# Will this change to a Trainium2 kernel pass its check?

The kernel runs 4 model parts in a row (lintf, samvit, mingru, tinystar) on the 8 cores of one Trainium2 chip. It is written with Tile and Bass and kept as a source tree under src/, which a build step joins into one file. The check builds it, runs it in the instruction-level simulator with the race detector on, and compares the outputs with a reference. The source before the change passes.

## The change

~~~diff
--- a/src/common/exchange.py
+++ b/src/common/exchange.py
@@ -5,7 +5,7 @@
 POOL = mybir.EngineType.Pool
 BUFFERS = {
     "state": ("lin_parts",),
-    "window": ("sam_other",),
+    "kv": ("sam_k", "sam_v"),
     "hidden_in": ("sam_hh",),
     "sums": ("sam_recv",),
     "normed": ("min_h",),
--- a/src/common/project.py
+++ b/src/common/project.py
@@ -1,11 +1,11 @@
 from src.common import mm, vectors
 from src.common.arena import bank
 from src.common.kit import P
-def project(k, s, b, w, x, kts, mts, n, bias, residual=None, ready=None, late=False, first=0):
-    out, ms = bank(k, b, [P, mts, n]), range(first, first + mts)
-    mms = [vectors.bias_mm(k, out[:, m - first, :], bias, m, n) for m in ms]
-    rest = [(out[:, m - first, :], *residual(m)) for m in ms] if residual else []
-    product = list(mm.features(lambda m: out[:, m - first, :], w, x, range(kts), ms, ready))
+def project(k, s, b, w, x, kts, mts, n, bias, residual=None, ready=None, late=False):
+    out = bank(k, b, [P, mts, n])
+    mms = [vectors.bias_mm(k, out[:, m, :], bias, m, n) for m in range(mts)]
+    rest = [(out[:, m, :], *residual(m)) for m in range(mts)] if residual else []
+    product = list(mm.features(lambda m: out[:, m, :], w, x, range(kts), range(mts), ready))
     return out, mm.chain(s.pe, mms + (product + rest if late else rest + product))
 def split_sum(k, s, tag, out, b, after):
     m = s.act.copy(k.t[f"{tag}_x2b"][:], out, after=after)
--- a/src/lintf/query.py
+++ b/src/lintf/query.py
@@ -12,6 +12,6 @@
     m = mm.chain(s.pe, mms)
     flat = "p a b -> p (a b)"
     elu1(k, s, q[:].rearrange(flat), out.rearrange(flat), k.t["lin_min"][:], [m], (0, 256, 512))
-    mm.idle(k, s, 6, plan.REST[1]["num"])
+    mm.idle(k, s, 3, plan.REST[1]["num"])
     s.holds(h, q, k.t["lin_min"], k.t["vec_lintf"], k.t["ident"], k.slot_of["lin_wq"], k.banks[plan.Q])
 
--- a/src/samvit/attention.py
+++ b/src/samvit/attention.py
@@ -9,7 +9,7 @@
     at = slice(PER * g, PER * g + PER)
     out = bank(k, plan.S[g], [P, PER, P])
     mms = [(out[:, i, :], k.t["sam_rev"][:], pb[:, PER * g + i]) for i in range(PER)]
-    mms += [(out[:, i, :], q[:, PER * g + i, :], keys[:, PER * g + i, :]) for i in range(PER)]
+    mms += [(out[:, i, :], q[:, PER * g + i, :], keys[:, :, PER * g + i, :]) for i in range(PER)]
     m = mm.chain(s.pe, mms)
     m = s.dve.tensor_reduce(mx[:, at], out, X, OP.max, negate=True, after=[m])
     for i in range(PER):
--- a/src/samvit/loads.py
+++ b/src/samvit/loads.py
@@ -1,6 +1,6 @@
 from src.common.stream import cols, rows
 def loads(ins):
-    for w in "qkv":
+    for w in "kvq":
         yield [("sam_w" + w, cols(ins["samvit_w_" + w]))]
     yield [("sam_wo", cols(ins["samvit_w_o"]))]
     for i in range(2):
--- a/src/samvit/plan.py
+++ b/src/samvit/plan.py
@@ -3,7 +3,8 @@
     ("const", "sam_rev", [P, P], BF),
     ("odd", "sam_pb", [P, 6, 2, 64], BF),
     ("odd", "sam_h", [P, 6, 64], BF),
-    ("recv", "sam_other", [P, 6, 64], BF),
+    ("recv", "sam_k", [P, 2, 6, 64], BF),
+    ("recv", "sam_v", [P, 768], BF),
     ("odd", "sam_q", [P, 6, P], BF),
     ("odd", "sam_mx", [P, 6], F32),
     ("odd", "sam_p", [P, 6, P], BF),
@@ -15,25 +16,22 @@
     ("odd", "sam_send", [P, 6, 64], BF, "sam_mix"),
     ("odd", "sam_x2", [P, 6, 64], F32),
     ("odd", "sam_a_c", [P, 4, 64], F32, "sam_x2"),
-    ("odd", "sam_all", [P, 6, P], BF, "sam_x2"),
     ("odd", "sam_x2b", [P, 6, 64], BF),
     ("odd", "sam_a_sq", [P, 4, 64], BF, "sam_x2b"),
     ("odd", "sam_sq", [P, 6, 64], BF),
-    ("odd", "sam_y", [P, 6, 64], BF),
-    ("odd", "sam_v", [P, 768], BF, "sam_sq"),
     ("odd", "sam_c", [P, 6, 64], F32),
     ("odd", "sam_a_t", [P, 6, 64], F32, "sam_c"),
     ("odd", "sam_own", [P, 6, 64], F32, "sam_c"),
-    ("odd", "sam_k", [P, 6, P], BF, "sam_c"),
     ("odd", "sam_rstd", [P, 64], F32),
     ("odd", "sam_a_rstd", [P, 64], F32, "sam_rstd"),
-    ("odd", "min_xt", [P, 4, 320], BF, "sam_p"),
+    ("odd", "min_xt", [P, 4, 320], BF, "sam_x2"),
     ("recv", "sam_hh", [P, 2, 6, 64], BF),
     ("recv", "sam_recv", [P, 6, 64], BF),
+    ("odd", "sam_y", [P, 6, 64], BF),
     ("odd", "sam_rows", [64, 768], BF, "sam_q"),
-    ("odd", "lin_rows0", [64, 512], BF, "sam_rinv"),
+    ("odd", "lin_rows0", [64, 512], BF, "sam_pt"),
 ]
-NORM_A, Q, K, V = (4, 5), 5, (6, 7), (4, 3)
+NORM_A, K, V, Q = (4, 5), 6, (7, 4), 5
 S, PT, DEN, MIX = (6, 7), (4, 5), 0, 1
 OUT, NORM_M = 2, (3, 0)
 MLP, ROWS = (4, 5, 6, 7, 1), 2
--- a/src/samvit/project_in.py
+++ b/src/samvit/project_in.py
@@ -5,26 +5,21 @@
 from src.samvit.config import EPS, FOLD, KT, N, SCALE, WIDTH
 def normed(k, s):
     y, h = k.t["lin_y1"], k.t["sam_h"]
-    norm.feature_norm(k, s, "sam_a", y[:], y[:], h, FOLD, WIDTH, EPS, "samvit_g_a", "samvit_b_a", plan.NORM_A, (None, None), idle=(3, 5, plan.K[0]))
+    norm.feature_norm(k, s, "sam_a", y[:], y[:], h, FOLD, WIDTH, EPS, "samvit_g_a", "samvit_b_a", plan.NORM_A, (None, None), idle=(3, 5, plan.K))
     s.holds(y, h, *(k.t["sam_a_" + n] for n in ("sq", "c", "t", "rstd")), k.t["ones"], k.t[EPS], k.t["cols_samvit"])
-def own_half(k, s):
-    s.pool.tensor_copy(k.t["sam_all"][:, :, 0:N], k.t["sam_h"][:])
-    s.holds(k.t["sam_h"], k.t["sam_all"])
 def keys_values(k, s):
-    h, keys, v, wv = k.t["sam_all"], k.t["sam_k"], k.t["sam_v"], k.w["sam_wv"]
-    ready = s.dve.tensor_copy(h[:, :, N:P], k.t["sam_other"][:])
-    for g in range(2):
-        at = slice(3 * g, 3 * g + 3)
-        w = mm.column_blocks([k.w["sam_wk"]], KT)
-        out, m = project.project(k, s, plan.K[g], w, lambda kt: h[:, kt, :], KT, 3, P, "samvit_b_k", ready=lambda kt: [ready], first=3 * g)
-        s.act.copy(keys[:, at, :], out, after=[m], last=[k.banks[plan.K[g]]])
+    h, k_all, v_all, wv = k.t["sam_h"], k.t["sam_k"], k.t["sam_v"], k.w["sam_wv"]
+    out, m = project.project(k, s, plan.K, mm.column_blocks([k.w["sam_wk"]], KT), lambda kt: h[:, kt, :], KT, KT, N, "samvit_b_k")
+    s.act.copy(k_all[:, 0], out, after=[m], last=[k.banks[plan.K]])
+    marks = []
     for g in range(2):
         b, at = plan.V[g], slice(g * 384, g * 384 + 384)
-        out = bank(k, b, [P, 384])
-        mms = [vectors.bias_row_mm(k, out[:, c * P : (c + 1) * P], "samvit_b_v", 3 * g + c, P) for c in range(3)]
+        out = bank(k, b, [N, 384])
+        mms = [vectors.bias_row_mm(k, out[:, c * P : (c + 1) * P], "samvit_b_v", 3 * g + c, N) for c in range(3)]
         m = mm.chain(s.pe, mms + [(out, h[:, kt, :], wv[:, kt, at]) for kt in range(KT)])
-        (s.dve.tensor_copy, s.act.copy)[g](v[:, at], out, after=[m], last=[k.banks[b]])
-    s.holds(h, keys, v, k.t["sam_other"], k.t["ident"], k.t["vec_samvit"], k.slot_of["sam_wk"], k.slot_of["sam_wv"])
+        marks.append((s.dve.tensor_copy, s.act.copy)[g](v_all[0:N, at], out, after=[m]))
+    s.holds(h, k_all, v_all, k.t["ident"], k.t["vec_samvit"], k.slot_of["sam_wk"], k.slot_of["sam_wv"], *(k.banks[b] for b in plan.V))
+    return marks
 def queries(k, s):
     h, q = k.t["sam_h"], k.t["sam_q"]
     out, m = project.project(k, s, plan.Q, mm.column_blocks([k.w["sam_wq"]], KT), lambda kt: h[:, kt, :], KT, KT, N, "samvit_b_q")
--- a/src/schedule.py
+++ b/src/schedule.py
@@ -87,18 +87,17 @@
 def samvit(k, take):
     with section(k, "sam_norm") as s:
         project_in.normed(k, s)
-    exchange.pair_swap(k, "window", [(k.t["sam_other"][:], k.t["sam_h"][:])])
+    with section(k, "sam_kv") as s:
+        project_in.keys_values(k, s)
+    exchange.pair_swap(k, "kv", [(k.t["sam_k"][:, 1], k.t["sam_k"][:, 0]), (k.t["sam_v"][64:128, :], k.t["sam_v"][0:64, :])])
     take(4)
     with section(k, "sam_q") as s:
-        project_in.own_half(k, s)
         project_in.queries(k, s)
         rows.to_rows(k, s, k.t["lin_y1"], k.t["lin_rows1"][:], lin_plan.REST[1]["rows"])
         s.holds(k.t["lin_rows1"], k.t["lin_y1"])
     outputs.send(k, "y0", 1)
     vectors.load(k, "tinystar", k.pool)
     first_half_mixed(k)
-    with section(k, "sam_kv") as s:
-        project_in.keys_values(k, s)
     with section(k, "sam_attention") as s:
         sam_second.attend(k, s, sam_attention.run(k, s))
     exchange.pair_swap(k, "hidden_in", [(k.t["sam_hh"][:, 1], k.t["sam_hh"][:, 0])])
~~~

## Review

Nothing is printed yet beyond the diff, which replaces the exchanged tile sam_other by two receive tiles, sam_k and sam_v, in BUFFERS of src/common/exchange.py. Where does src/ define pair_swap and BUFFERS, and which lines still use sam_other, sam_all, sam_k, sam_v, plan.K, plan.V or plan.Q?

~~~text
$ grep -rnE 'pair_swap|BUFFERS|sam_other|sam_all|sam_k|sam_v|plan\.[KVQ]\b|"window"|"recv"|"odd"|own_half' src
src/tinystar/queries.py:14:    out, m = project.project(k, s, plan.Q, w, lambda kt: h[:, kt, :], KT, KT, N, "tinystar_b_q", ready=lambda kt: [ready[kt]])
src/tinystar/queries.py:15:    mq = s.dve.tensor_scalar_mul(qs[:], out, SCALE, after=[m], last=[k.banks[plan.Q]])
src/tinystar/plan.py:9:    ("odd", "tin_a_sq", [P, 4, 12], BF),
src/tinystar/plan.py:10:    ("odd", "tin_a_c", [P, 4, 12], F32),
src/tinystar/plan.py:11:    ("odd", "tin_a_t", [P, 6, 12], F32),
src/tinystar/plan.py:12:    ("odd", "tin_a_rstd", [P, 12], F32),
src/tinystar/plan.py:13:    ("odd", "tin_h", [P, 6, 12], BF),
src/tinystar/plan.py:14:    ("odd", "tin_qs", [P, 6, 12], BF),
src/tinystar/plan.py:15:    ("odd", "tin_m1", [P, 144], F32),
src/tinystar/plan.py:16:    ("odd", "tin_m2", [P, 144], F32),
src/tinystar/plan.py:17:    ("odd", "tin_m3", [P, 144], BF),
src/tinystar/plan.py:18:    ("odd", "tin_m", [72, 2], F32),
src/tinystar/plan.py:19:    ("odd", "tin_d", [72, 2, 72], BF),
src/tinystar/plan.py:20:    ("odd", "tin_p", [P, 7, 144], BF),
src/tinystar/plan.py:21:    ("odd", "tin_rinv", [P, 144], F32),
src/tinystar/plan.py:22:    ("odd", "tin_mix", [P, 6, 12], BF),
src/tinystar/plan.py:23:    ("odd", "tin_tmp", [P, 6, 6], BF),
src/tinystar/plan.py:24:    ("odd", "tin_x2", [P, 6, 12], F32),
src/tinystar/plan.py:25:    ("odd", "tin_x2b", [P, 6, 12], BF),
src/tinystar/plan.py:26:    ("odd", "tin_sq", [P, 6, 12], BF),
src/tinystar/plan.py:27:    ("odd", "tin_c", [P, 6, 12], F32),
src/tinystar/plan.py:28:    ("odd", "tin_t", [P, 6, 12], F32),
src/tinystar/plan.py:29:    ("odd", "tin_rstd", [P, 12], F32),
src/tinystar/plan.py:30:    ("odd", "tin_hn", [P, 6, 12], BF),
src/tinystar/plan.py:31:    ("recv", "tin_hh", [P, 8, 72], BF),
src/tinystar/plan.py:32:    ("odd", "tin_hid", [P, 3, 96], BF),
src/tinystar/plan.py:33:    ("odd", "tin_part", [P, 8, 72], BF),
src/tinystar/plan.py:34:    ("recv", "tin_parts", [P, 8, 72], BF),
src/tinystar/plan.py:35:    ("odd", "tin_y", [P, 6, 12], BF),
src/tinystar/plan.py:36:    ("recv", "tin_rows", [96, 768], BF),
src/samvit/project_in.py:8:    norm.feature_norm(k, s, "sam_a", y[:], y[:], h, FOLD, WIDTH, EPS, "samvit_g_a", "samvit_b_a", plan.NORM_A, (None, None), idle=(3, 5, plan.K[0]))
src/samvit/project_in.py:10:def own_half(k, s):
src/samvit/project_in.py:11:    s.pool.tensor_copy(k.t["sam_all"][:, :, 0:N], k.t["sam_h"][:])
src/samvit/project_in.py:12:    s.holds(k.t["sam_h"], k.t["sam_all"])
src/samvit/project_in.py:14:    h, keys, v, wv = k.t["sam_all"], k.t["sam_k"], k.t["sam_v"], k.w["sam_wv"]
src/samvit/project_in.py:15:    ready = s.dve.tensor_copy(h[:, :, N:P], k.t["sam_other"][:])
src/samvit/project_in.py:19:        out, m = project.project(k, s, plan.K[g], w, lambda kt: h[:, kt, :], KT, 3, P, "samvit_b_k", ready=lambda kt: [ready], first=3 * g)
src/samvit/project_in.py:20:        s.act.copy(keys[:, at, :], out, after=[m], last=[k.banks[plan.K[g]]])
src/samvit/project_in.py:22:        b, at = plan.V[g], slice(g * 384, g * 384 + 384)
src/samvit/project_in.py:27:    s.holds(h, keys, v, k.t["sam_other"], k.t["ident"], k.t["vec_samvit"], k.slot_of["sam_wk"], k.slot_of["sam_wv"])
(99 lines in all)
~~~

The lines that came back show sam_other, sam_all, sam_k and sam_v used in src/samvit/project_in.py, but the listing was cut before any definition of pair_swap or BUFFERS; that remains open. How does src/common/exchange.py, the file with the diff's BUFFERS hunk, guard the send and receive of each swapped pair?

~~~text
$ cat -n src/common/exchange.py | sed -n '1,75p'
1	from contextlib import contextmanager
2	from concourse import mybir
3	from concourse.replica_groups import get_hbm_peer
4	from src.common.plan import GROUPS
5	POOL = mybir.EngineType.Pool
6	BUFFERS = {
7	    "state": ("lin_parts",),
8	    "window": ("sam_other",),
9	    "hidden_in": ("sam_hh",),
10	    "sums": ("sam_recv",),
11	    "normed": ("min_h",),
12	    "x": ("min_x",),
13	    "z": ("min_z",),
14	    "step": ("tin_hh",),
15	    "step_sums": ("tin_parts",),
16	    "y3": ("tin_rows",),
17	}
18	@contextmanager
19	def opened(k, gathers):
20	    outs = [k.t[n][:] for names in BUFFERS.values() for n in names] + [g[:, :] for g in gathers.values()]
21	    names = [*BUFFERS, *gathers]
22	    with k.tc.collective(replica_groups=GROUPS, sems=len(names), shared_outs=outs) as cc:
23	        k.cc, k.cc_sem = cc, dict(zip(names, cc.sems))
24	        yield
25	def all_gather(k, name, dst, src, pattern):
26	    inc = k.cc.remote_dma_broadcast_einops(dst, src, remote_sem=k.cc_sem[name], repeat=pattern)
27	    k.cc.wait_inc(k.cc_sem[name], inc, acquire=[dst])
28	def all_to_all(k, name, dst, src, pattern):
29	    inc = k.cc.remote_dma_broadcast_einops(dst, src, remote_sem=k.cc_sem[name], rearrange=pattern)
30	    k.cc.wait_inc(k.cc_sem[name], inc, acquire=[dst])
31	def pair_swap(k, name, moves):
32	    sem = k.cc_sem[name]
33	    for arm in k.tc.SwitchCoreId([POOL], n=128):
34	        to = get_hbm_peer(arm.pa)
35	        for dst, src in moves:
36	            k.cc.remote_dma(dst, src, remote_sem=sem, pid=to.peer_pid, routing_id=to.peer_routing_id, dma_engine_mask=to.peer_dma_mask)
37	    k.cc.wait_inc(sem, 16 * len(moves), acquire=[dst for dst, _ in moves])
~~~

Lines 31-37 show pair_swap issuing each move with one semaphore and waiting for 16 times the number of moves, acquiring the destinations; lines 20-23 share whole BUFFERS tiles. Where does src/common/arena.py, imported for bank in the diff's project.py hunk, place recv and odd tiles and banks, and what does the alias field do?

~~~text
$ cat -n src/common/arena.py | sed -n '1,60p'
1	from contextlib import contextmanager
2	from src.common.kit import BF, F32, P
3	PRIVATE = ("const", "recv", "keys")
4	SHARED = ("even", "odd")
5	SLOT = 4608
6	def size_of(shape, dtype):
7	    n = 4 if dtype == F32 else 2
8	    for s in shape[1:]:
9	        n *= s
10	    return (n + 31) // 32 * 32
11	def layout(plans, slots):
12	    end = {r: 0 for r in PRIVATE + SHARED}
13	    spots = {}
14	    for plan in plans:
15	        at = {r: end[r] if r in PRIVATE else 0 for r in end}
16	        for region, name, shape, dtype, *over in plan:
17	            assert name not in spots, name
18	            if over:
19	                spots[name] = spots[over[0]]
20	                continue
21	            spots[name] = (region, at[region])
22	            at[region] += size_of(shape, dtype)
23	        for r in end:
24	            end[r] = max(end[r], at[r])
25	    base, total = {}, slots * SLOT * 2
26	    for r in PRIVATE + SHARED:
27	        base[r], total = total, total + end[r]
28	    return {name: base[region] + at for name, (region, at) in spots.items()}, total
29	def check_apart(plans, spots, apart):
30	    size = {name: size_of(shape, dtype) for plan in plans for _, name, shape, dtype, *_ in plan}
31	    for ones, others in apart:
32	        for a in ones:
33	            for b in others:
34	                assert spots[a] + size[a] <= spots[b] or spots[b] + size[b] <= spots[a], (a, b)
35	@contextmanager
36	def placed(k, plans, slots, apart=()):
37	    nc = k.nc
38	    spots, total = layout(plans, slots)
39	    check_apart(plans, spots, apart)
40	    with nc.sbuf_tensor("arena", [P, total // 2], BF) as arena:
41	        base = nc.lookup_mloc(arena).addr
42	        for plan in plans:
43	            for _, name, shape, dtype, *_ in plan:
44	                k.t[name] = nc.alloc_sbuf_tensor_at(name, list(shape), dtype, offset=base + spots[name])
45	        k.slots = [nc.alloc_sbuf_tensor_at(f"slot{i}", [P, SLOT], BF, offset=base + i * SLOT * 2) for i in range(slots)]
46	        k.banks = [nc.alloc_psum_tensor(f"bank{i}", [P, 512], F32) for i in range(8)]
47	        yield
48	def bank(k, i, shape, dtype=F32, base=0):
49	    n = 1
50	    for s in shape[1:]:
51	        n *= s
52	    ap = k.banks[i][:, :]
53	    if dtype == BF:
54	        ap = ap.bitcast(BF)
55	    ap = ap[base : base + shape[0], 0:n]
56	    if len(shape) == 3:
57	        ap = ap.rearrange("p (a b) -> p a b", a=shape[1])
58	    return ap
~~~

The lines of src/common/exchange.py show the swap and its single wait, but not what stands ahead of it on the Pool engine. In src/schedule.py, the last file of the diff, what runs before and after samvit's swaps, and where do first_half_mixed and take place work relative to them?

~~~text
$ cat -n src/schedule.py | sed -n '20,99p'
20	from src.samvit import project_in
21	from src.samvit import second as sam_second
22	from src.tinystar import attention as tin_attention
23	from src.tinystar import keys as tin_keys
24	from src.tinystar import loads as tin_loads
25	from src.tinystar import plan as tin_plan
26	from src.tinystar import queries
27	from src.tinystar import second as tin_second
28	SLOTS = 16
29	FLAT = "p a b -> p (a b)"
30	ORDER = [*range(16), 0, 6, 7, 8, 9, 10, 11, 12, 13, 1, 2]
31	PLANS = (consts.PLAN, vectors.PLAN, lin_plan.TENSORS, sam_plan.TENSORS, min_plan.TENSORS, tin_plan.TENSORS)
32	def run(tc, ins, outs):
33	    with ExitStack() as es:
34	        k = Kit(tc, ins, outs)
35	        es.enter_context(arena.placed(k, PLANS, SLOTS, min_plan.APART))
36	        k.gathers = outputs.gathers(k)
37	        es.enter_context(exchange.opened(k, k.gathers))
38	        es.enter_context(tc.manual_schedule())
39	        groups = [*lin_loads.loads(ins), *sam_loads.loads(ins), *min_loads.loads(ins), *tin_loads.loads(ins)]
40	        groups[16:16] = [tin_loads.past(ins, "k"), tin_loads.past(ins, "v")]
41	        take = Stream(k, groups, ORDER).take
42	        pid = setup.first(k, take)
43	        take(3)
44	        sam_bias.load(k, k.sp, pid)
45	        setup.zeros(k)
46	        lintf(k, take)
47	        samvit(k, take)
48	        mingru(k, take)
49	        tinystar(k, take)
50	def lintf(k, take):
51	    with section(k, "lin_in") as s:
52	        state.run(k, s, norm_in.run(k, s, norm_in.stats(k, s)))
53	    exchange.all_gather(k, "state", k.t["lin_parts"][:], k.t["lin_part"][:].rearrange(FLAT), "R p c -> S p R c")
54	    take(6, sent="lin_part")
55	    vectors.load(k, "samvit", k.pool)
56	    vectors.load(k, "mingru", k.pool)
57	    with section(k, "lin_q") as s:
58	        query.run(k, s)
59	    with section(k, "cols_lintf") as s:
60	        vectors.columns(k, s, "lintf", 2)
61	    with section(k, "lin_attend1") as s:
62	        x2 = lin_second.output(k, s, 1, mix.mixed(k, s, 1, mix.state(k, s)))
63	        ready = lin_second.normed(k, s, 1, *x2)
64	        tables.use(k, "gelu")
65	        ring = Ring(*lin_plan.REST[1]["ring"])
66	        lin_second.down(k, s, ring, 1, x2[0], lin_second.up(k, s, ring, ready))
67	    tables.use(k, "ln_exp")
68	    with section(k, "cols_samvit") as s:
69	        vectors.columns(k, s, "samvit", 3)
70	def first_half_mixed(k):
71	    with section(k, "lin_mixed0") as s:
72	        mix.mixed(k, s, 0)
73	def first_half_output(k):
74	    with section(k, "lin_output0") as s:
75	        lin_second.output(k, s, 0, None)
76	def first_half_norm(k):
77	    with section(k, "lin_norm0") as s:
78	        lin_second.normed(k, s, 0, None, None)
79	def first_half_mlp(k):
80	    with section(k, "lin_mlp0") as s:
81	        ring = Ring(*lin_plan.REST[0]["ring"])
82	        marks = lin_second.up(k, s, ring)
83	        tables.use(k, "ln_exp")
84	        m = lin_second.down(k, s, ring, 0, None, marks)
85	        rows.to_rows(k, s, k.t["lin_y0"], k.t["lin_rows0"][:], lin_plan.REST[0]["rows"], [m])
86	        s.holds(k.t["lin_rows0"])
87	def samvit(k, take):
88	    with section(k, "sam_norm") as s:
89	        project_in.normed(k, s)
90	    exchange.pair_swap(k, "window", [(k.t["sam_other"][:], k.t["sam_h"][:])])
91	    take(4)
92	    with section(k, "sam_q") as s:
93	        project_in.own_half(k, s)
94	        project_in.queries(k, s)
95	        rows.to_rows(k, s, k.t["lin_y1"], k.t["lin_rows1"][:], lin_plan.REST[1]["rows"])
96	        s.holds(k.t["lin_rows1"], k.t["lin_y1"])
97	    outputs.send(k, "y0", 1)
98	    vectors.load(k, "tinystar", k.pool)
99	    first_half_mixed(k)
~~~

The arena lines show that an over field puts a tile at another tile's address and that odd plans restart at zero, while recv tiles are private; schedule.py lines 87-99 were cut at first_half_mixed. Which consumers follow in src/schedule.py after line 99?

~~~text
$ cat -n src/schedule.py | sed -n '99,170p'
99	    first_half_mixed(k)
100	    with section(k, "sam_kv") as s:
101	        project_in.keys_values(k, s)
102	    with section(k, "sam_attention") as s:
103	        sam_second.attend(k, s, sam_attention.run(k, s))
104	    exchange.pair_swap(k, "hidden_in", [(k.t["sam_hh"][:, 1], k.t["sam_hh"][:, 0])])
105	    take(6)
106	    first_half_output(k)
107	    tables.use(k, "gelu")
108	    with section(k, "sam_mlp") as s:
109	        sam_second.mlp(k, s)
110	    exchange.pair_swap(k, "sums", [(k.t["sam_recv"][:], k.t["sam_send"][:])])
111	    with section(k, "tin_pair_keys") as s:
112	        tin_keys.pair_keys(k, s)
113	    tables.use(k, "ln_exp")
114	    with section(k, "min_cols") as s:
115	        vectors.columns(k, s, "mingru", 0)
116	    with section(k, "min_gain") as s:
117	        stats.fold_gain(k, s)
118	def mingru(k, take):
119	    with section(k, "sam_finish") as s:
120	        stats.normed(k, s, sam_second.finish(k, s, 4))
121	    exchange.all_gather(k, "normed", k.t["min_h"][:], k.t["min_sh"][:].rearrange(FLAT), "R p c -> S p R c")
122	    exchange.all_gather(k, "x", k.t["min_x"][:], k.t["sam_y"][:, 0:4, :].rearrange(FLAT), "R p c -> S p R c")
123	    take(1, arrived="min_h")
124	    first_half_norm(k)
125	    tables.use(k, "silu")
126	    with section(k, "sam_rows") as s:
127	        rows.to_rows(k, s, k.t["sam_y"], k.t["sam_rows"][:], sam_plan.ROWS)
128	        s.holds(k.t["sam_y"], k.t["sam_rows"], k.t["ident"])
129	    with section(k, "tin_cols") as s:
130	        vectors.columns(k, s, "tinystar", 1)
131	    with section(k, "tin_turn") as s:
132	        tin_keys.turn(k, s, range(6))
133	    with section(k, "min_gates") as s:
134	        gates.run(k, s)
135	    tables.use(k, "gelu")
136	    exchange.all_to_all(k, "z", k.t["min_z"][:], k.t["min_zs"][:].rearrange(FLAT), "R p (S c) -> S p R c")
137	    take(4, sent="min_zs")
138	    with section(k, "min_own") as s:
139	        own.run(k, s)
140	    first_half_mlp(k)
141	    outputs.send(k, "y1")
142	    outputs.send(k, "y0", 0)
143	    with section(k, "tin_pair_values") as s:
144	        tin_keys.pair_values(k, s)
145	    take(2)
146	    outputs.store(k, "y1")
147	    outputs.store(k, "y0")
148	    with section(k, "min_attend") as s:
149	        min_second.attend(k, s)
150	    with section(k, "min_mlp") as s:
151	        min_second.mlp(k, s)
152	    tables.use(k, "ln_exp")
153	def tinystar(k, take):
154	    with section(k, "tin_attention") as s:
155	        ready = queries.normed(k, s)
156	        q = queries.spread_heads(k, s, ready)
157	        mk, mv = queries.new_key_value(k, s)
158	        p = tin_attention.probabilities(k, s, tin_attention.maxima(k, s, q, mk))
159	        tin_second.attend(k, s, tin_attention.values(k, s, p, mv))
160	    tables.use(k, "gelu")
161	    exchange.all_gather(k, "step", k.t["tin_hh"][:], k.t["tin_hn"][:].rearrange(FLAT), "R p c -> S p R c")
162	    with section(k, "min_rows") as s:
163	        rows.to_rows(k, s, k.t["min_y"], k.t["min_rows"][:], min_plan.ROWS)
164	        s.holds(k.t["min_y"], k.t["min_rows"], k.t["ident"])
165	    outputs.send(k, "y2")
166	    with section(k, "tin_mlp") as s:
167	        tin_second.mlp(k, s)
168	    exchange.all_to_all(k, "step_sums", k.t["tin_parts"][:], k.t["tin_part"][:].rearrange(FLAT), "R p (S c) -> S p R c")
169	    outputs.store(k, "y2")
170	    with section(k, "tin_finish") as s:
~~~

The arena lines show placement depends on each plan's list order, sizes and alias field, so the moved sam_y, min_xt and lin_rows0 need the full list. What are all the tiles, shapes and aliases in src/samvit/plan.py, the plan file of the diff, and which bank numbers does it set?

~~~text
$ cat -n src/samvit/plan.py | sed -n '1,50p'
1	from src.common.kit import BF, F32, P
2	TENSORS = [
3	    ("const", "sam_rev", [P, P], BF),
4	    ("odd", "sam_pb", [P, 6, 2, 64], BF),
5	    ("odd", "sam_h", [P, 6, 64], BF),
6	    ("recv", "sam_other", [P, 6, 64], BF),
7	    ("odd", "sam_q", [P, 6, P], BF),
8	    ("odd", "sam_mx", [P, 6], F32),
9	    ("odd", "sam_p", [P, 6, P], BF),
10	    ("odd", "sam_pt", [P, 6, P], BF),
11	    ("odd", "sam_hid", [P, 12, P], BF, "sam_p"),
12	    ("odd", "sam_rinv", [P, 6, 64], F32),
13	    ("odd", "sam_t", [P, 6, 64], F32, "sam_rinv"),
14	    ("odd", "sam_mix", [P, 6, 64], BF),
15	    ("odd", "sam_send", [P, 6, 64], BF, "sam_mix"),
16	    ("odd", "sam_x2", [P, 6, 64], F32),
17	    ("odd", "sam_a_c", [P, 4, 64], F32, "sam_x2"),
18	    ("odd", "sam_all", [P, 6, P], BF, "sam_x2"),
19	    ("odd", "sam_x2b", [P, 6, 64], BF),
20	    ("odd", "sam_a_sq", [P, 4, 64], BF, "sam_x2b"),
21	    ("odd", "sam_sq", [P, 6, 64], BF),
22	    ("odd", "sam_y", [P, 6, 64], BF),
23	    ("odd", "sam_v", [P, 768], BF, "sam_sq"),
24	    ("odd", "sam_c", [P, 6, 64], F32),
25	    ("odd", "sam_a_t", [P, 6, 64], F32, "sam_c"),
26	    ("odd", "sam_own", [P, 6, 64], F32, "sam_c"),
27	    ("odd", "sam_k", [P, 6, P], BF, "sam_c"),
28	    ("odd", "sam_rstd", [P, 64], F32),
29	    ("odd", "sam_a_rstd", [P, 64], F32, "sam_rstd"),
30	    ("odd", "min_xt", [P, 4, 320], BF, "sam_p"),
31	    ("recv", "sam_hh", [P, 2, 6, 64], BF),
32	    ("recv", "sam_recv", [P, 6, 64], BF),
33	    ("odd", "sam_rows", [64, 768], BF, "sam_q"),
34	    ("odd", "lin_rows0", [64, 512], BF, "sam_rinv"),
35	]
36	NORM_A, Q, K, V = (4, 5), 5, (6, 7), (4, 3)
37	S, PT, DEN, MIX = (6, 7), (4, 5), 0, 1
38	OUT, NORM_M = 2, (3, 0)
39	MLP, ROWS = (4, 5, 6, 7, 1), 2
~~~

The arena and exchange lines leave open how the readers of sam_k, sam_v and sam_hh wait for the swap. In src/samvit/attention.py, which the diff's keys hunk touches, in what order do scores, transposes and the value product read keys and values, and which tiles does each hold?

~~~text
$ cat -n src/samvit/attention.py | sed -n '1,60p'
1	from src.common import mm, softmax
2	from src.common.arena import bank
3	from src.common.kit import ACT, BF, OP, P, X
4	from src.samvit import plan
5	from src.samvit.config import KT, N
6	PER = 3
7	def scores(k, s, g):
8	    q, keys, pb, mx, p = (k.t["sam_" + n] for n in ("q", "k", "pb", "mx", "p"))
9	    at = slice(PER * g, PER * g + PER)
10	    out = bank(k, plan.S[g], [P, PER, P])
11	    mms = [(out[:, i, :], k.t["sam_rev"][:], pb[:, PER * g + i]) for i in range(PER)]
12	    mms += [(out[:, i, :], q[:, PER * g + i, :], keys[:, PER * g + i, :]) for i in range(PER)]
13	    m = mm.chain(s.pe, mms)
14	    m = s.dve.tensor_reduce(mx[:, at], out, X, OP.max, negate=True, after=[m])
15	    for i in range(PER):
16	        j = PER * g + i
17	        m = s.act.activation(p[:, j, :], out[:, i, :], ACT.Exp, bias=mx[:, j : j + 1], after=[m], last=[k.banks[plan.S[g]]] if i == PER - 1 else ())
18	    return m
19	def flipped(k, s, g, ready, copy):
20	    p, pt = k.t["sam_p"], k.t["sam_pt"]
21	    at = slice(PER * g, PER * g + PER)
22	    tp = bank(k, plan.PT[g], [P, PER, P], BF)
23	    m = mm.transposes(s.pe, ((tp[:, i, :], p[:, PER * g + i, :]) for i in range(PER)), k.t["ident"][:], after=[ready])
24	    return copy(pt[:, at, :], tp, after=[m], last=[k.banks[plan.PT[g]]])
25	def run(k, s):
26	    pt, v, rinv, mix = k.t["sam_pt"], k.t["sam_v"], k.t["sam_rinv"], k.t["sam_mix"]
27	    ready = [scores(k, s, g) for g in range(2)]
28	    flat = [flipped(k, s, 0, ready[0], s.dve.tensor_copy), flipped(k, s, 1, ready[1], s.act.copy)]
29	    out = bank(k, plan.MIX, [P, KT, N])
30	    sums = lambda out: [[(out[a : a + 64], k.t["ones"][:, a : a + 64], pt[:, :, a : a + 64])] for a in (0, 64)]
31	    md = softmax.inverse_sums(k, s, plan.DEN, [P, KT, N], sums, rinv[:], flat)
32	    for a in (0, 64):
33	        m = mm.chain(s.pe, ((out[a : a + 64, i, :], v[:, 128 * i + a : 128 * i + a + 64], pt[:, i, a : a + 64]) for i in range(KT)))
34	    m = s.dve.tensor_tensor(mix[:], out, rinv[:], OP.mult, after=[m, md], last=[k.banks[plan.MIX]])
35	    s.holds(*(k.t["sam_" + n] for n in ("q", "k", "v", "pb", "mx", "p", "pt", "rinv", "rev")), k.t["ident"], k.t["ones"])
36	    return m
~~~

Scores read keys one block of 128 features at a time (line 12) and line 33 reads all 128 rows of sam_v; plan.py puts sam_y before sam_c. Hazards: release of sam_v written by two engines; min_xt on sam_x2, 2560 bytes against sam_x2's 1536, reaching sam_x2b and sam_sq; lin_rows0 on sam_pt. Where are section, holds and idle defined and these tiles used?

~~~text
$ grep -rnE 'def (section|holds|idle|chain|acquire|release)\b|min_xt|sam_y\b|sam_x2|sam_sq|lin_rows0|APART|"sam_pt"|sam_hh|sam_" \+|SECOND' src
src/samvit/plan.py:10:    ("odd", "sam_pt", [P, 6, P], BF),
src/samvit/plan.py:16:    ("odd", "sam_x2", [P, 6, 64], F32),
src/samvit/plan.py:17:    ("odd", "sam_a_c", [P, 4, 64], F32, "sam_x2"),
src/samvit/plan.py:18:    ("odd", "sam_all", [P, 6, P], BF, "sam_x2"),
src/samvit/plan.py:19:    ("odd", "sam_x2b", [P, 6, 64], BF),
src/samvit/plan.py:20:    ("odd", "sam_a_sq", [P, 4, 64], BF, "sam_x2b"),
src/samvit/plan.py:21:    ("odd", "sam_sq", [P, 6, 64], BF),
src/samvit/plan.py:22:    ("odd", "sam_y", [P, 6, 64], BF),
src/samvit/plan.py:23:    ("odd", "sam_v", [P, 768], BF, "sam_sq"),
src/samvit/plan.py:30:    ("odd", "min_xt", [P, 4, 320], BF, "sam_p"),
src/samvit/plan.py:31:    ("recv", "sam_hh", [P, 2, 6, 64], BF),
src/samvit/plan.py:34:    ("odd", "lin_rows0", [64, 512], BF, "sam_rinv"),
src/samvit/attention.py:8:    q, keys, pb, mx, p = (k.t["sam_" + n] for n in ("q", "k", "pb", "mx", "p"))
src/samvit/attention.py:20:    p, pt = k.t["sam_p"], k.t["sam_pt"]
src/samvit/attention.py:26:    pt, v, rinv, mix = k.t["sam_pt"], k.t["sam_v"], k.t["sam_rinv"], k.t["sam_mix"]
src/samvit/attention.py:35:    s.holds(*(k.t["sam_" + n] for n in ("q", "k", "v", "pb", "mx", "p", "pt", "rinv", "rev")), k.t["ident"], k.t["ones"])
src/samvit/second.py:7:    y, mix, x2, x2b, hh = (k.t[n] for n in ("lin_y1", "sam_mix", "sam_x2", "sam_x2b", "sam_hh"))
src/samvit/second.py:14:    s.holds(y, mix, x2, x2b, hh, *(k.t["sam_" + n] for n in ("sq", "c", "t", "rstd")), k.slot_of["sam_wo"])
src/samvit/second.py:17:    hh, hid, x2, own, send = (k.t["sam_" + n] for n in ("hh", "hid", "x2", "own", "send"))
src/samvit/second.py:29:    y, own, recv = k.t["sam_y"], k.t["sam_own"], k.t["sam_recv"]
src/schedule.py:35:        es.enter_context(arena.placed(k, PLANS, SLOTS, min_plan.APART))
src/schedule.py:85:        rows.to_rows(k, s, k.t["lin_y0"], k.t["lin_rows0"][:], lin_plan.REST[0]["rows"], [m])
src/schedule.py:86:        s.holds(k.t["lin_rows0"])
src/schedule.py:104:    exchange.pair_swap(k, "hidden_in", [(k.t["sam_hh"][:, 1], k.t["sam_hh"][:, 0])])
src/schedule.py:122:    exchange.all_gather(k, "x", k.t["min_x"][:], k.t["sam_y"][:, 0:4, :].rearrange(FLAT), "R p c -> S p R c")
src/schedule.py:127:        rows.to_rows(k, s, k.t["sam_y"], k.t["sam_rows"][:], sam_plan.ROWS)
src/schedule.py:128:        s.holds(k.t["sam_y"], k.t["sam_rows"], k.t["ident"])
src/common/mm.py:1:def chain(pe, mms, after=(), last=()):
src/common/mm.py:9:def idle(k, s, n, b, after=()):
src/common/section.py:29:    def holds(self, *tensors):
src/common/section.py:36:def section(k, name):
src/common/exchange.py:9:    "hidden_in": ("sam_hh",),
src/mingru/stats.py:13:    x, sq, rs, sh = k.t["sam_y"][:, 0:KT, :], k.t["min_ssq"], k.t["min_srs"], k.t["min_sh"]
src/mingru/stats.py:19:    s.holds(k.t["sam_y"], sq, rs, sh, k.t["ones"], k.t[EPS])
src/mingru/plan.py:29:APART = [(("lin_x2", "lin_hn", "lin_hid", "lin_y0"), ("min_own", "min_zs")), (("lin_x2", "lin_hn"), ("min_th", "min_feed", "min_side", "min_keep", "min_shut", "min_trail"))]
src/mingru/own.py:4:    x, xt, own = k.t["min_x"], k.t["min_xt"], k.t["min_own"]
~~~

The grep put section and holds in src/common/section.py (holds at 29, section at 36), idle in src/common/mm.py line 9, and printed min_xt only in src/mingru/own.py line 4 beside its plan entry. Open hazard: sam_v is written by DVE and Activation. Does a hold release after the last instruction of every engine that touched the tile?

~~~text
$ cat -n src/common/section.py | sed -n '1,75p'
1	from contextlib import contextmanager
2	NAMES = ("pe", "act", "dve", "pool")
3	class Lane:
4	    def __init__(self, name, engine, sem, done):
5	        self.engine, self.sem, self.done, self.n, self.passed = engine, sem, done, 0, {}
6	        self.serial = name == "pool"
7	    def wait(self, *marks):
8	        for lane, n in filter(None, marks):
9	            if self.passed.get(id(lane), 0) < n:
10	                self.engine.wait_ge(lane.sem, n)
11	                self.passed[id(lane)] = n
12	    def count(self, inst, last=()):
13	        inst.then_inc(self.sem, 1)
14	        self.n += 1
15	        if last:
16	            self.done.setdefault((self.sem, self.n), []).extend(t[:] for t in last)
17	        return self, self.n
18	    def __getattr__(self, name):
19	        call = getattr(self.engine, name)
20	        def counted(*args, after=(), last=(), **kw):
21	            self.wait(*after, (self, self.n) if self.serial else None)
22	            return self.count(call(*args, **kw), last)
23	        return counted
24	class Section:
25	    def __init__(self, k):
26	        self.done, self.held = {}, []
27	        self.lanes = [Lane(n, getattr(k, n), k.sems[n], self.done) for n in NAMES]
28	        self.pe, self.act, self.dve, self.pool = self.lanes
29	    def holds(self, *tensors):
30	        self.held += [t[:] for t in tensors]
31	    def close(self):
32	        for lane in self.lanes:
33	            if lane.n:
34	                self.done.setdefault((lane.sem, lane.n), []).extend(self.held)
35	@contextmanager
36	def section(k, name):
37	    s = Section(k)
38	    with k.tc.tile_critical(name=name, done=s.done):
39	        yield s
40	        s.close()
~~~

Yes: close (lines 31-34) puts each held tile on the final count of each lane that counted an instruction, so sam_v's DVE and Activation writes are both covered. Removing own_half, which held sam_h, leaves queries open. Does queries hold sam_h itself, and do lintf or mingru own odd or recv tiles?

~~~text
$ grep -rnE 'holds\(h, q|holds\(x, |yield \[|yield |for w in "|"(odd|recv|keys)", "(lin|min|tin_k|tin_v|vec)|take\([0-9]\)|def idle' src
src/tinystar/queries.py:24:    s.holds(h, qs, q, k.t["swap"], k.t["ident"], k.t["vec_tinystar"], k.slot_of["tin_wq"], k.banks[plan.SWAP])
src/tinystar/plan.py:3:    ("keys", "tin_kt", [P, 6, 5, P], BF),
src/tinystar/plan.py:7:    ("keys", "tin_kn", [P, P], BF),
src/tinystar/plan.py:8:    ("keys", "tin_vn", [P, P], BF),
src/tinystar/loads.py:10:    yield [("tin_wq", cols(ins["tinystar_w_q"]))]
src/tinystar/loads.py:11:    yield [("tin_wkk", side_by_side(ins["tinystar_w_k"], ins["tinystar_w_k"])), ("tin_wv", cols(ins["tinystar_w_v"]))]
src/tinystar/loads.py:12:    yield [("tin_wo", cols(ins["tinystar_w_o"]))]
src/tinystar/loads.py:13:    yield [("tin_up0", cols(ins["tinystar_w_up"])), ("tin_down0", rows(ins["tinystar_w_down"], 0, 3))]
src/samvit/project_in.py:33:    s.holds(h, q, k.t["ident"], k.t["vec_samvit"], k.slot_of["sam_wq"], k.banks[plan.Q])
src/samvit/plan.py:30:    ("odd", "min_xt", [P, 4, 320], BF, "sam_p"),
src/samvit/plan.py:34:    ("odd", "lin_rows0", [64, 512], BF, "sam_rinv"),
src/samvit/loads.py:3:    for w in "qkv":
src/samvit/loads.py:4:        yield [("sam_w" + w, cols(ins["samvit_w_" + w]))]
src/samvit/loads.py:5:    yield [("sam_wo", cols(ins["samvit_w_o"]))]
src/samvit/loads.py:7:        yield [(f"sam_up{i}", cols(ins["samvit_w_up"], i * 768, i * 768 + 768))]
src/samvit/loads.py:9:        yield [(f"sam_down{i}", rows(ins["samvit_w_down"], i * 6, i * 6 + 6))]
src/schedule.py:43:        take(3)
src/schedule.py:91:    take(4)
src/schedule.py:105:    take(6)
src/schedule.py:145:    take(2)
src/common/mm.py:9:def idle(k, s, n, b, after=()):
src/common/mm.py:25:            yield (out(m), w(kt, m), x(kt), ready(kt)) if ready and i == 0 else (out(m), w(kt, m), x(kt))
src/common/section.py:39:        yield s
src/common/gelu.py:23:        yield lo, b, out, mm.chain(s.pe, mms, after=credit)
src/mingru/gates.py:10:        yield out, mm.chain(s.pe, [(out, w[:, kt, i, :], h[:, 0:FROM, kt * 64 : kt * 64 + 64]) for kt in range(KT)])
src/mingru/plan.py:3:    ("recv", "min_h", [P, 8, 256], BF),
src/mingru/plan.py:4:    ("recv", "min_x", [P, 8, 256], BF),
src/mingru/plan.py:5:    ("odd", "min_sh", [P, 4, 64], BF),
src/mingru/plan.py:6:    ("odd", "min_srs", [P, 64], F32),
src/mingru/plan.py:7:    ("recv", "min_z", [P, 8, 40], BF),
src/mingru/plan.py:8:    ("odd", "min_ssq", [P, 4, 64], BF),
src/mingru/own.py:8:    s.holds(x, xt, own)
src/mingru/loads.py:3:    yield [("min_w3", side_by_side(*(ins["mingru_w_" + c] for c in "yuf")))]
src/mingru/loads.py:4:    yield [("min_wo", rows(ins["mingru_w_o"], 0, 8))]
src/mingru/loads.py:7:        yield [(f"min_gate{i}", cols(ins["mingru_w_mgate"], *at)), (f"min_up{i}", cols(ins["mingru_w_mup"], *at))]
src/mingru/loads.py:8:    yield [("min_down0", rows(ins["mingru_w_mdown"], 0, 8))]
src/mingru/loads.py:9:    yield [("min_down1", rows(ins["mingru_w_mdown"], 8, 12))]
src/lintf/query.py:16:    s.holds(h, q, k.t["lin_min"], k.t["vec_lintf"], k.t["ident"], k.slot_of["lin_wq"], k.banks[plan.Q])
src/lintf/norm_in.py:24:    s.holds(x, st, mv, rs, xn, h, *(k.banks[b] for b in plan.TP), k.t["ident"], k.t["cols_first"], k.t[EPS])
src/lintf/plan.py:13:    ("recv", "lin_parts", [P, 8, 260], BF),
(45 lines in all)
~~~

queries does hold sam_h and sam_q (project_in.py line 33), and min_sh, min_srs and min_ssq are odd tiles at the start of the region; the lin load lines were cut. Open: pair_swap now moves sam_v rows 0-63 into rows 64-127. What does the library's remote_dma require of partitions?

~~~text
$ grep -rnE 'def (remote_dma|wait_inc)\b|dma_engine_mask.*(=|assert)|assert .*(partition|pid|shared|remote)|shared_outs|def _?(check|assert)_.*remote' lib/concourse
(library or docs, not printed)
~~~

The last result gave no SBUF figure. SBUF capacity, the library's rule for moving rows 0-63 to rows 64-127, and the lintf load lines therefore stay open. Does the changed kernel pass?

## Verdict

1. The change projects each core's keys and values first and swaps those instead of sam_h; queries follow the swap.
2. Before, sam_other was copied into sam_all. Now the peer fills sam_k[:, 1] and sam_v rows 64-127, disjoint from the local halves.
3. Count: exchange.py line 37 waits for 16 x 2 moves = 32 on the "kv" semaphore and acquires both destinations. No other user of "kv" appears in the lines read.
4. Waits: section.py lines 31-34 put held tiles on the final count of each lane that counted an instruction, so both writers of sam_v are covered. queries holds sam_h (project_in.py line 33), so losing own_half opens nothing.
5. Odd placement after the change: sam_pt 5408-6944, sam_x2 9248-10784, sam_sq 11552-12320, sam_c 12320-13856, sam_y 14112-14880. min_xt takes 9248 + 2560 = 11808, short of sam_c and sam_y; lin_rows0 takes 5408-6432, clear of min_xt. own.py line 8 and schedule.py line 86 hold them.
6. Loads: slots 6-8 are reused in take(6), after attention. That k, v and q lie there is likely; the lintf load lines were not printed.
7. Values: peer halves keep the order own, then other, matching sam_pb's [2, 64].
8. Open: recv grows by 1536 + 1536 - 768 = 2304 bytes against an unseen capacity, and the shifted-partition transfer. The memory risk weighs most; it likely fits.

Forecast: passes.

## The check

~~~text
tile_stack_lintf_samvit_mingru_tinystar.py: 50 modules, 1480 lines
Relative error of output 0 in the simulator: 2.576e-03
Relative error of output 1 in the simulator: 3.557e-03
Relative error of output 2 in the simulator: 4.698e-03
Relative error of output 3 in the simulator: 5.228e-03
1 passed
~~~

## What the pass rests on

The changed kernel passes, with relative errors from 2.576e-03 to 5.228e-03. The safety candidate is the count 16 * len(moves) in src/common/exchange.py line 37, now 32 for two moves on one semaphore. Where does lib/concourse/tile.py define wait_inc and remote_dma, and does it compare the count with the increments issued?

~~~text
$ grep -rnE 'def wait_inc|def remote_dma|def collective|wait_inc|increments|SemaphoreRace' lib/concourse/tile.py
(library or docs, not printed)
~~~

The grep pointed to lib/concourse/tile.py: wait_inc at line 727, remote_dma at 1108; it did not show whether the count is compared with the sends. Do lines 727-806 say what the marker does, and do they compare the count with the sends?

~~~text
$ cat -n lib/concourse/tile.py | sed -n '727,806p'
(library or docs, not printed)
~~~

Lines 727-806 of lib/concourse/tile.py say that later accesses of the acquired buffers wait for the declared gain, that the marker, by default and on a semaphore that is not a kept one, executes nothing itself, and show no comparison with the sends. With two moves raising one semaphore, what does the check report when the declared gain is 16 instead of 32?

The count 16 * len(moves) in src/common/exchange.py line 37 makes the readers of sam_k and sam_v wait for both transfers of the "kv" swap. With 16, the sam_attention section's reads of sam_k and sam_v may start when the semaphore has gained half of the 32 that the two moves bring, while part of sam_k[:, 1] or sam_v[64:128] is likely still in flight. The single-move swaps keep their count of 16.

~~~diff
--- a/src/common/exchange.py
+++ b/src/common/exchange.py
@@ -34,5 +34,5 @@
         to = get_hbm_peer(arm.pa)
         for dst, src in moves:
             k.cc.remote_dma(dst, src, remote_sem=sem, pid=to.peer_pid, routing_id=to.peer_routing_id, dma_engine_mask=to.peer_dma_mask)
-    k.cc.wait_inc(sem, 16 * len(moves), acquire=[dst for dst, _ in moves])
+    k.cc.wait_inc(sem, 16, acquire=[dst for dst, _ in moves])
 
~~~

The build likely accepts the kernel, and the simulator's race detector should stop it with a semaphore race on the kv semaphore, since increments of two transfers can meet a wait for 16; a data race on the peer's late write against the PE reads is second.

~~~text
tile_stack_lintf_samvit_mingru_tinystar.py: 50 modules, 1480 lines
E   concourse.bass_interp.WorkerRaceCondition: Worker process crashed during simulation: 3 (exit code 1), 4 (exit code 1)
E   Worker 3 raised bass_rust.SemaphoreRace: Pool (I-11962) waits for semaphore $108 collective_1_88 >= 16, which can be met by core 3 (I-980) (incremented it to 16) and also by core 3 (I-981) (incremented it to 32): on hardware the wait may pass after either.
E   (The other workers' errors are in this exception's `raised`, and on stderr.)
1 failed
~~~

## Why

The "kv" swap sends two moves on one semaphore: sam_k[:, 0] to the peer's sam_k[:, 1], and sam_v rows 0-63 to rows 64-127. Line 37 of src/common/exchange.py declares 16 * len(moves), here 32, and names both destinations in acquire. With 32 the kernel passed. With 16 and nothing else altered, the race detector raised SemaphoreRace: a Pool wait for at least 16 on collective_1_88 could be met by I-980, which raised it to 16, and also by I-981, which raised it to 32. The runs isolate that count; they do not isolate the section holds, the moved aliases of min_xt and lin_rows0, or the load order. In these runs, the versions whose swaps declared 16 per move passed, and the one that declared 16 for a two-move swap failed.

Read before the verdict: src/common/exchange.py:1-75, src/common/arena.py:1-60, src/schedule.py:20-99, src/schedule.py:99-170, src/samvit/plan.py:1-50, src/samvit/attention.py:1-60, src/common/section.py:1-75.
